# Will this change to a Trainium2 kernel pass its check?

The kernel runs 4 model parts in a row (deberta, vae, musicgen, opt350) on the 8 cores of one Trainium2 chip. It is written with Tile and Bass and kept as a source tree under src/, which a build step joins into one file. The check builds it, runs it in the instruction-level simulator with the race detector on, and compares the outputs with a reference. The source before the change passes.

## The change

~~~diff
--- a/src/musicgen/layer.py
+++ b/src/musicgen/layer.py
@@ -21,17 +21,18 @@
         else:
             nc.vector.tensor_scalar_mul(t[:], ps, scale)
         return t
+    def prepare(self):
+        nc = self.env.nc
+        self.weights.cols.turn()
+        self.mask, self.pick = self.buf("mask"), self.buf("pick")
+        causal_mask(self.env, self.mask, MASKED)
+        nc.gpsimd.memset(self.pick[:], 0.0)
+        nc.gpsimd.affine_select(out=self.pick[:], in_=self.pick[:], pattern=[[-1, NEXT]], compare_op=ALU.not_equal, fill=0.125, base=NEXT - T, channel_multiplier=1)
     def source(self):
-        env, nc = self.env, self.env.nc
-        self.weights.cols.turn()
+        env = self.env
         memt = transposed(env, self.buf("memT"), self.weights.mem, DM)
         self.ckt = self._copy("ckT", columns_product(env, self.w["ck"], memt, KM, T))
         self.cv = self._copy("cv", rows_product(env, self.w["cv"], memt, KM, T))
-        self.mask = self.buf("mask")
-        causal_mask(env, self.mask, MASKED)
-        self.pick = self.buf("pick")
-        nc.gpsimd.memset(self.pick[:], 0.0)
-        nc.gpsimd.affine_select(out=self.pick[:], in_=self.pick[:], pattern=[[-1, NEXT]], compare_op=ALU.not_equal, fill=0.125, base=NEXT - T, channel_multiplier=1)
     def take(self, odd_rows):
         mine, self.got = self.buf("mine"), self.buf("got")
         x = Spread(self.env, self.got[:], 64)
@@ -50,14 +51,16 @@
             normalize(self.env, halves[0], mean, rs, t[:, HALVES[0]])
         gained_transpose(self.env, t, T, KD // times, cols[f"g_{norm}"], cols[f"b_{norm}"], ht, times)
         return ht
-    def _add_output(self, weight, mt, x, name, warm):
+    def _add_output(self, weight, mt, x, name, meanwhile):
         env, nc = self.env, self.env.nc
         self.x.gather(self.all[:], mt[:])
         self.x.close()
         banks = [env.banks("a") for _ in HALVES]
         for ps, half in zip(banks, x):
             nc.tensor.matmul(ps[:], lhsT=env.consts.ident[:], rhs=half, start=True, stop=False)
-        env.consts.warm(env, warm)
+        env.tc.no_sync_barrier()
+        meanwhile()
+        env.tc.no_sync_barrier()
         y, stats = self.buf(name), RowStats(env, T, 2)
         for h, (ps, at) in enumerate(zip(banks, HALVES)):
             for r in range(KD):
@@ -66,7 +69,7 @@
         for ps, at in zip(banks, HALVES):
             nc.scalar.copy(out=y[:, at], in_=ps[:])
         return y, stats, [ps[:] for ps in banks]
-    def self_attention(self, warm):
+    def self_attention(self, meanwhile):
         env = self.env
         self._open()
         stats = RowStats(env, T, 1)
@@ -76,15 +79,15 @@
         kt = self._copy("kT", columns_product(env, self.w["k"], ht, KD, T), act=True)
         v = self._copy("v", rows_product(env, self.w["v"], ht, KD, T), act=True)
         mt = two_heads(env, self.buf, qt, kt, v, self.mask)
-        self.y, self.stats, self.ps = self._add_output("o", mt, (self.got[:], self.got[:]), "x1", warm)
-    def cross_attention(self, warm):
+        self.y, self.stats, self.ps = self._add_output("o", mt, (self.got[:], self.got[:]), "x1", meanwhile)
+    def cross_attention(self, meanwhile):
         env = self.env
         self._open()
         ht = self._transposed(self.stats, self.ps, "c")
         qt = self._copy("qT", columns_product(env, self.w["cq"], ht, KD, T), -SCALE)
         mt = two_heads(env, self.buf, qt, self.ckt, self.cv)
         env.nc.scalar.preload_act_table(ACT.Gelu_apprx_tanh)
-        self.y, self.stats, self.ps = self._add_output("co", mt, [self.y[:, at] for at in HALVES], "x2", warm)
+        self.y, self.stats, self.ps = self._add_output("co", mt, [self.y[:, at] for at in HALVES], "x2", meanwhile)
     def mlp(self):
         env, nc = self.env, self.env.nc
         self.parts24, part = self.buf("parts24"), self.buf("part24")
--- a/src/musicgen/plan.py
+++ b/src/musicgen/plan.py
@@ -30,8 +30,8 @@
     Buf("m_pick", (24,), BF, "m1", "m3"),
     Buf("m_part24", (KD * 24,), BF, "m3", "m3"),
     Buf("m_parts24", (8, KD * 24), BF, "m2", "o1"),
-    Buf("m_part", (D,), BF, "o1", "o2"),
-    Buf("m_parts", (8, OWN_D), BF, "o1", "o2"),
+    Buf("m_part", (D,), BF, "m3", "o2"),
+    Buf("m_parts", (8, OWN_D), BF, "m3", "o2"),
     Buf("m_own", (OWN_D,), BF, "o1", "o2"),
     Buf("m_y", (D,), BF, "o1", "o2"),
 ]
--- a/src/opt350/layer.py
+++ b/src/opt350/layer.py
@@ -56,7 +56,7 @@
         x.gather(got[:], mt[:])
         x.close()
         ps, self.x1 = self._start(self.xt, 0), self.buf("x1")
-        fill()
+        self.env.consts.warm(env, 3)
         self._norm(self._tiles("o", got, KD, KD, ps), "a", self.x1)
     def mlp(self, fill):
         env, nc = self.env, self.env.nc
--- a/src/schedule.py
+++ b/src/schedule.py
@@ -79,23 +79,30 @@
     y0_main = d.collect(d.main)
     v.attention(rest.step)
     m.take(v.odd_rows)
+    m.prepare()
     rest.drain()
     v.all_rows()
     y0_main.store()
-    m.source()
     hold(m.got[:])
     o.weights.output()
-    m.self_attention(9)
+    def first_wait():
+        m.source()
+        env.consts.warm(env, 4)
+    def second_wait():
+        o.keys()
+        env.consts.warm(env, 3)
+    m.self_attention(first_wait)
     y0_rest = d.collect(d.rest)
     hold(m.all[:])
     o.weights.mlp()
-    m.cross_attention(9)
+    m.cross_attention(second_wait)
     y0_rest.store()
     y1_all = v.collect()
     m.mlp()
-    o.keys()
+    rest.add(m.output())
+    rest.step(1)
     y1_all.store()
-    rest.add(m.output())
     o.attention(m.parts24, rest.step)
     o.mlp(rest.step)
+    rest.drain()
 
~~~

## Review

The diff moves the calls of source, keys and output in src/schedule.py and widens the lifetimes of m_part and m_parts in src/musicgen/plan.py. From the hunk in src/schedule.py: in what order do the stages run?

~~~text
$ cat -n src/schedule.py | sed -n '40,102p'
40	        env.banks = Banks(banks, ROLES)
41	        stages(env)
42	def stages(env):
43	    d, v, m, o = deberta.Layer(env), vae.Layer(env), musicgen.Layer(env), opt350.Layer(env)
44	    env.stream = Stream(env)
45	    d.load_first()
46	    env.consts = Consts(env)
47	    env.consts.warm(env, 8)
48	    hold = env.stream.hold
49	    d.project()
50	    d.attend()
51	    hold(d.mix_main[:])
52	    v.w.convs()
53	    v.w.projections()
54	    m.weights.outputs()
55	    d.main.attention_output(d.mix_main, d.own_main)
56	    v.prepare()
57	    d.main.up()
58	    rest = Filler(env.tc)
59	    rest.add(d.rest.attention_output(d.mix_rest, d.own_rest))
60	    d.main.down(rest.step)
61	    rest.drain()
62	    v.w.turn()
63	    v.share_first(d.main.t, d.cols["g_m"], d.cols["b_m"])
64	    rest.add(d.rest.mlp())
65	    d.main.result(v.xh[:, :, HALO : HALO + OWN], KC)
66	    rest.step(2)
67	    hold(v.got[:8])
68	    m.weights.source()
69	    v.first(rest.step)
70	    rest.step(2)
71	    hold(v.got[:8])
72	    m.weights.projections()
73	    v.second(rest.step)
74	    rest.add(v.w.turn_keys(), first=True)
75	    rest.step(5)
76	    hold(v.all[:])
77	    m.weights.mlp()
78	    o.weights.early()
79	    y0_main = d.collect(d.main)
80	    v.attention(rest.step)
81	    m.take(v.odd_rows)
82	    rest.drain()
83	    v.all_rows()
84	    y0_main.store()
85	    m.source()
86	    hold(m.got[:])
87	    o.weights.output()
88	    m.self_attention(9)
89	    y0_rest = d.collect(d.rest)
90	    hold(m.all[:])
91	    o.weights.mlp()
92	    m.cross_attention(9)
93	    y0_rest.store()
94	    y1_all = v.collect()
95	    m.mlp()
96	    o.keys()
97	    y1_all.store()
98	    rest.add(m.output())
99	    o.attention(m.parts24, rest.step)
100	    o.mlp(rest.step)
~~~

The stage order is at lines 85 to 100: source ran before self_attention, keys after mlp, and output after y1_all.store. Stage names are not shown in those lines. From the plan hunk: which lifetimes do mask, pick, memT, ckT, cv, m_part and m_parts have in src/musicgen/plan.py?

~~~text
$ cat -n src/musicgen/plan.py | sed -n '1,40p'
1	from src.common.arena import Buf
2	from src.common.env import BF, F32
3	from src.musicgen.config import D, DM, KD, KF, KM, OWN_D, OWN_FF, T
4	BUFFERS = [
5	    Buf("m_vec", (128,), BF, "v1", "m1"),
6	    Buf("m_vecT", (48,), F32, "m1", "m3"),
7	    Buf("m_mem", (DM,), BF, "v1", "m1"),
8	    Buf("m_memT", (KM, T), BF, "m1", "m1"),
9	    *(Buf(f"m_w_{n}", (KM, OWN_D), BF, "v1", "m1") for n in ("ck", "cv")),
10	    Buf("m_ckT", (T,), BF, "m1", "m2"),
11	    Buf("m_cv", (OWN_D,), BF, "m1", "m2"),
12	    *(Buf(f"m_w_{n}", (KD, OWN_D), BF, "v2", "m1") for n in "qkv"),
13	    Buf("m_w_cq", (KD, OWN_D), BF, "v2", "m2"),
14	    Buf("m_w_o", (KD, D), BF, "d_mlp", "m1"),
15	    Buf("m_w_co", (KD, D), BF, "d_mlp", "m2"),
16	    Buf("m_w_up", (KD, OWN_FF), BF, "v3", "m3"),
17	    Buf("m_w_down", (KF, D), BF, "v3", "o2"),
18	    Buf("m_mask", (T,), BF, "m1", "m1"),
19	    Buf("m_mine", (512,), BF, "v3", "m1"),
20	    Buf("m_got", (512,), BF, "v3", "m1"),
21	    Buf("m_x1", (D,), BF, "m1", "m2"),
22	    Buf("m_x2", (D,), BF, "m2", "o2"),
23	    Buf("m_t", (D,), BF, "m1", "m3"),
24	    Buf("m_hT", (KD, T), BF, "m1", "m3"),
25	    *(Buf(f"m_{n}", (T,), BF, "m1", "m2") for n in ("qT", "kT", "v", "mixT")),
26	    Buf("m_p", (2, T), F32, "m1", "m2"),
27	    *(Buf(f"m_{n}", (2, T), BF, "m1", "m2") for n in ("pb", "pT")),
28	    Buf("m_all", (8, T), BF, "m1", "m2", 2),
29	    Buf("m_hid", (KF, T), BF, "m3", "o2"),
30	    Buf("m_pick", (24,), BF, "m1", "m3"),
31	    Buf("m_part24", (KD * 24,), BF, "m3", "m3"),
32	    Buf("m_parts24", (8, KD * 24), BF, "m2", "o1"),
33	    Buf("m_part", (D,), BF, "o1", "o2"),
34	    Buf("m_parts", (8, OWN_D), BF, "o1", "o2"),
35	    Buf("m_own", (OWN_D,), BF, "o1", "o2"),
36	    Buf("m_y", (D,), BF, "o1", "o2"),
37	]
~~~

The stage order in src/schedule.py is known, but stage names such as m1, m3 and o1 in the diff are not yet tied to it. From the Buf lines of the plan hunk: where are Buf, the stage names and the placing of tiles defined across src/?

~~~text
$ grep -rnE 'Buf\(|STAGES|class .*(Arena|Buf|Filler|Banks|Spread|Consts)|def (buf|place|hold|warm|banks|turn|keys|output|early|step|drain|add)\b' src
src/opt350/layer.py:14:    def keys(self):
src/opt350/plan.py:6:    Buf("o_vec", (128,), BF, "v3", "m3"),
src/opt350/plan.py:7:    Buf("o_vecT", (56,), F32, "m2", "o2"),
src/opt350/plan.py:8:    *(Buf(f"o_w_{n}", (KD, 128), BF, "v3", "o1") for n in "qkv"),
src/opt350/plan.py:9:    Buf("o_kp", (B, 2 * E), BF, "v3", "m3"),
src/opt350/plan.py:10:    Buf("o_vp", (B, 2 * E), BF, "v3", "o1"),
src/opt350/plan.py:11:    Buf("o_kT", (B, S), BF, "m2", "o1"),
src/opt350/plan.py:12:    Buf("o_w_o", (KD, D), BF, "m1", "o1"),
src/opt350/plan.py:13:    Buf("o_w_up", (KD, OWN_FF), BF, "m2", "o2"),
src/opt350/plan.py:14:    Buf("o_w_down", (KF, D), BF, "m2", "o2"),
src/opt350/plan.py:15:    Buf("o_unfold", (B,), F32, "m2", "o1"),
src/opt350/plan.py:16:    Buf("o_ramp", (B,), F32, "m2", "o1"),
src/opt350/plan.py:17:    Buf("o_heads", (2, E), F32, "m2", "o1"),
src/opt350/plan.py:18:    Buf("o_xT", (KD, B), BF, "o1", "o1"),
src/opt350/plan.py:19:    *(Buf(f"o_{n}", (B,), F32, "o1", "o1") for n in ("kn", "vn", "new")),
src/opt350/plan.py:20:    Buf("o_qb", (B, 2), BF, "m2", "o1"),
src/opt350/plan.py:21:    Buf("o_rows", (2, D), BF, "m2", "o2"),
src/opt350/plan.py:22:    Buf("o_sT", (BH,), F32, "o1", "o1"),
src/opt350/plan.py:23:    Buf("o_sn", (B, 2), F32, "o1", "o1"),
src/opt350/plan.py:24:    *(Buf(f"o_{n}", (S + 1,), F32, "o1", "o1") for n in ("p", "pn")),
src/opt350/plan.py:25:    Buf("o_pT", (BH,), BF, "o1", "o1"),
src/opt350/plan.py:26:    Buf("o_last", (128,), F32, "o1", "o1"),
src/opt350/plan.py:27:    Buf("o_mixT", (B,), BF, "o1", "o1"),
src/opt350/plan.py:28:    Buf("o_all", (8, B), BF, "m3", "o1"),
src/opt350/plan.py:29:    Buf("o_c", (KD, B), F32, "o1", "o2"),
src/opt350/plan.py:30:    Buf("o_w", (KD, B), BF, "o1", "o2"),
src/opt350/plan.py:31:    Buf("o_x1", (KD, B), BF, "o1", "o2"),
src/opt350/plan.py:32:    Buf("o_u", (KF, B), F32, "o2", "o2"),
src/opt350/plan.py:33:    Buf("o_hid", (KF, B), BF, "o2", "o2"),
src/opt350/plan.py:34:    Buf("o_part", (KD * B,), BF, "o2", "o2"),
src/opt350/plan.py:35:    Buf("o_parts", (8, KD * B), BF, "o1", "o2"),
src/opt350/plan.py:36:    Buf("o_yT", (KD, B), BF, "o2", "o2"),
src/opt350/plan.py:37:    Buf("o_y", (D,), BF, "o2", "o2"),
src/opt350/weights.py:13:    def early(self):
src/opt350/weights.py:20:    def output(self):
src/stages.py:1:STAGES = ("d_in", "d_att", "d_mlp", "v1", "v2", "v3", "m1", "m2", "m3", "o1", "o2")
src/deberta/project.py:21:    def add(self, lo, n):
src/deberta/project.py:61:    def add(self, i):
src/deberta/plan.py:6:    Buf("d_x", (2, D), BF, "d_in", "d_in", 6),
src/deberta/plan.py:7:    Buf("d_xT", (KD, T), BF, "d_in", "d_att"),
(166 lines in all)
~~~

STAGES stands at src/stages.py:1; that list of 166 lines was cut and left the arena and Filler definitions unshown. Both m_mask (m1, m1) and m_pick (m1, m3) in src/musicgen/plan.py begin at m1, yet prepare would run before rest.drain. From the import at plan.py:1: which code in src/common decides placement, and which code steps the Filler?

~~~text
$ grep -rnE 'class |def ' src/common
src/common/products.py:2:def transposed(env, out, x, cols, rows=128):
src/common/products.py:9:def columns_product(env, w, ht, steps, n, cols=slice(0, 128), ps=None):
src/common/products.py:14:def rows_product(env, w, ht, steps, n, cols=slice(0, 128), ps=None):
src/common/products.py:19:def sum_parts(env, parts, cols):
src/common/arena.py:4:class Buf:
src/common/arena.py:5:    def __init__(self, name, cols, dtype, first, last, bufs=1):
src/common/arena.py:13:def place(bufs, stages, limit):
src/common/arena.py:31:def peaks(bufs, stages):
src/common/arena.py:34:class Arena:
src/common/arena.py:35:    def __init__(self, env, pool, bufs, stages, limit):
src/common/arena.py:40:    def __call__(self, name):
src/common/arena.py:43:class Banks:
src/common/arena.py:45:    def __init__(self, pool, roles):
src/common/arena.py:47:    def __call__(self, role, dtype=F32, cols=None):
src/common/stream.py:3:class Stream:
src/common/stream.py:4:    def __init__(self, env):
src/common/stream.py:8:    def load(self, tiles, copies, queue=None):
src/common/stream.py:16:    def hold(self, t):
src/common/stream.py:19:def rows_first(env, name, ap, queue=None):
src/common/stream.py:23:class Columns:
src/common/stream.py:24:    def __init__(self, env, name, rows):
src/common/stream.py:27:    def add(self, key, vec):
src/common/stream.py:33:    def add_halves(self, key, first, second):
src/common/stream.py:38:    def load(self, queue=None):
src/common/stream.py:40:    def turn(self):
src/common/stream.py:46:    def __getitem__(self, key):
src/common/counters.py:1:class Counter:
src/common/counters.py:2:    def __init__(self, tc, name):
src/common/counters.py:4:    def mark(self, inst):
src/common/counters.py:8:    def wait(self, engine, n):
src/common/counters.py:12:def done(counters, tiles, early=()):
src/common/routes.py:4:class Arm:
src/common/routes.py:5:    def __init__(self, arm):
src/common/routes.py:7:    def _peer(self, src, dst):
src/common/routes.py:9:    def to(self, dst):
src/common/routes.py:12:    def increments(self, src, dst):
src/common/routes.py:14:def arms(tc):
src/common/weave.py:2:class Filler:
src/common/weave.py:3:    def __init__(self, tc):
src/common/weave.py:5:    def add(self, pieces, first=False):
(86 lines in all)
~~~

The plan of musicgen fixes stages for each Buf but not addresses, and the definition list names place and Arena (src/common/arena.py:13 and 34) without their bodies. Following the import at src/musicgen/plan.py:1: how does src/common/arena.py place a Buf?

~~~text
$ cat -n src/common/arena.py | sed -n '1,60p'
1	from concourse import mybir
2	from src.common.env import F32
3	ALIGN = 32
4	class Buf:
5	    def __init__(self, name, cols, dtype, first, last, bufs=1):
6	        self.name, self.cols, self.dtype, self.bufs = name, tuple(cols), dtype, bufs
7	        self.first, self.last = first, last
8	        n = mybir.dt.size(dtype)
9	        for c in self.cols:
10	            n *= c
11	        self.slot = -(-n // ALIGN) * ALIGN
12	        self.size = self.slot * bufs
13	def place(bufs, stages, limit):
14	    at = {s: i for i, s in enumerate(stages)}
15	    span = {b.name: (at[b.first], at[b.last]) for b in bufs}
16	    assert len(span) == len(bufs), "two buffers share a name"
17	    order = sorted(bufs, key=lambda b: (-(b.size * (1 + span[b.name][1] - span[b.name][0])), -b.size, b.name))
18	    placed, offsets = [], {}
19	    for b in order:
20	        lo, hi = span[b.name]
21	        busy = sorted((o, o + n) for o, n, l, h in placed if l <= hi and lo <= h)
22	        offset = 0
23	        for a, z in busy:
24	            if a - offset >= b.size:
25	                break
26	            offset = max(offset, z)
27	        assert offset + b.size <= limit, f"no room for {b.name}: {b.size} bytes from {offset}, limit {limit}"
28	        placed.append((offset, b.size, lo, hi))
29	        offsets[b.name] = offset
30	    return offsets
31	def peaks(bufs, stages):
32	    at = {s: i for i, s in enumerate(stages)}
33	    return {s: sum(b.size for b in bufs if at[b.first] <= i <= at[b.last]) for i, s in enumerate(stages)}
34	class Arena:
35	    def __init__(self, env, pool, bufs, stages, limit):
36	        self.pool, self.env = pool, env
37	        self.bufs = {b.name: b for b in bufs}
38	        self.offsets = place(bufs, stages, limit)
39	        self.top = max(self.offsets[b.name] + b.size for b in bufs)
40	    def __call__(self, name):
41	        b = self.bufs[name]
42	        return self.pool.tile([128, *b.cols], b.dtype, name=name, offset=self.offsets[name], bufs=b.bufs)
43	class Banks:
44	    BANK = 2048
45	    def __init__(self, pool, roles):
46	        self.pool, self.roles = pool, roles
47	    def __call__(self, role, dtype=F32, cols=None):
48	        first, width, slots = self.roles[role]
49	        cols = cols or width * self.BANK // mybir.dt.size(dtype)
50	        return self.pool.tile([128, cols], dtype, name=f"ps_{role}", tag=f"ps_{role}", offset=first * self.BANK, bufs=slots)
~~~

place keeps apart only Bufs whose stage spans meet, at src/common/arena.py:20-26, and Arena.__call__ at line 42 opens a tile at a fixed offset; how an overlap is resolved is not shown there. Since prepare precedes rest.drain, the deberta rest pieces may hold bytes of m_mask or m_pick: which deberta Bufs live up to v3, from the plan file named in the earlier list?

~~~text
$ cat -n src/deberta/plan.py | sed -n '1,50p'
1	from src.common.arena import Buf
2	from src.common.env import BF, F32
3	from src.deberta.config import D, KD, KF, OWN_MAIN, OWN_REST, RT, T
4	from src.deberta.inputs import WA, WB, WR
5	BUFFERS = [
6	    Buf("d_x", (2, D), BF, "d_in", "d_in", 6),
7	    Buf("d_xT", (KD, T), BF, "d_in", "d_att"),
8	    *(Buf(f"d_w{n}", (KD, 192), BF, "d_in", "d_in") for n in "kv"),
9	    Buf("d_wq", (KD, 192), BF, "d_in", "d_att"),
10	    Buf("d_vec1", (128,), BF, "d_in", "d_in"),
11	    Buf("d_vec1T", (2,), F32, "d_in", "d_in"),
12	    Buf("d_bv", (128,), BF, "d_in", "d_in"),
13	    Buf("d_qtmp", (512,), F32, "d_in", "d_att"),
14	    Buf("d_neg", (1,), F32, "d_in", "d_att"),
15	    Buf("d_pick", (2,), F32, "d_in", "d_att"),
16	    Buf("d_kT", (T,), BF, "d_in", "d_att"),
17	    Buf("d_qa", (T,), BF, "d_in", "d_att"),
18	    Buf("d_qb", (640,), BF, "d_in", "d_att"),
19	    Buf("d_v", (RT, 2, 65), BF, "d_in", "d_att"),
20	    *(Buf(f"d_bias_{n}", (w,), BF, "d_in", "d_att") for n, w in (("a", WA), ("b", WB), ("r", WR))),
21	    Buf("d_s", (T,), F32, "d_att", "d_att", 2),
22	    Buf("d_p", (T,), BF, "d_att", "d_att", 2),
23	    Buf("d_pT", (T,), BF, "d_att", "d_att", 2),
24	    Buf("d_low", (2,), F32, "d_att", "d_att", 2),
25	    Buf("d_inv", (4,), F32, "d_att", "d_att"),
26	    Buf("d_mixn", (4, 64), BF, "d_att", "d_att", 2),
27	    Buf("d_send", (8, OWN_MAIN), BF, "d_att", "d_att"),
28	    Buf("d_send_rest", (8, OWN_REST), BF, "d_att", "d_att"),
29	    Buf("d_mix", (8, OWN_MAIN), BF, "d_att", "d_mlp"),
30	    Buf("d_mix_rest", (8, OWN_REST), BF, "d_att", "d_mlp"),
31	    Buf("d_own", (D,), BF, "d_in", "d_mlp"),
32	    Buf("d_own_rest", (D,), BF, "d_in", "d_mlp"),
33	    Buf("d_wo", (8, D), BF, "d_in", "d_mlp"),
34	    Buf("d_up", (KD, KF * 128), BF, "d_in", "v2"),
35	    Buf("d_down", (KF, D), BF, "d_in", "v3"),
36	    Buf("d_vec2", (128,), BF, "d_in", "d_att"),
37	    Buf("d_vec2T", (60,), F32, "d_att", "v3"),
38	    Buf("d_rows", (2, D), BF, "d_in", "d_mlp"),
39	    Buf("dm_t", (D,), BF, "d_mlp", "v1"),
40	    Buf("dm_x1T", (KD, OWN_MAIN), BF, "d_mlp", "d_mlp"),
41	    Buf("dm_hid", (KF, OWN_MAIN), BF, "d_mlp", "d_mlp"),
42	    Buf("dm_y", (D,), BF, "v1", "v3"),
43	    *(Buf(f"dr_{n}", (KD, OWN_REST), t, "d_mlp", "v3") for n, t in (("z", F32), ("c", F32), ("w", BF), ("x1T", BF), ("yT", BF))),
44	    Buf("dr_hid", (KF, OWN_REST), BF, "v1", "v3"),
45	    Buf("dr_y", (D,), BF, "v2", "m1"),
46	]
~~~

The bytes of an m1 tile are free only against stages that do not meet m1. What is left open is the semantics of overlap in pool.tile. From arena.py:42: where in lib/concourse does a tile pool handle overlap?

~~~text
$ grep -rnE 'offset.*overlap|overlap.*(tile|release)|def (tile|release|no_sync_barrier|add_release|_release)|no_sync_barrier' lib/concourse
(library or docs, not printed)
~~~

src/deberta/plan.py:34-35 ends d_up at v2 and d_down at v3, and the dr_ tiles of lines 43-44 live to v3, so m1 tiles m_vecT, m_mask and m_pick, opened by prepare before rest.drain, may share their bytes. tile_autobufs.py:3614 refers to a live-overlap error. From the Buf lists: which sizes do the config names give?

~~~text
$ grep -rnE 'Buf\("?.*"v_|Buf\(f"v_|Buf\("c_|^(D|DM|KD|KF|KM|OWN_D|OWN_FF|T|KD, .*|D, .*|T, .*|OWN_MAIN.*|B, .*|B|E|S|RT|WA|WB|WR|OWN_REST|HALO.*|OWN|BH|NEXT) ?=|^[A-Z_]+(, [A-Z_]+)* = |LIMIT|ROLES = ' src
src/opt350/config.py:1:B, D, E, S, FF = 24, 1024, 64, 128, 4096
src/opt350/config.py:2:KD = D // 128
src/opt350/config.py:3:OWN_FF = 512
src/opt350/config.py:4:KF = OWN_FF // 128
src/opt350/config.py:5:EPS = 1e-05
src/opt350/config.py:6:SCALE = 0.125
src/opt350/plan.py:4:BH = 2 * B
src/opt350/plan.py:5:BUFFERS = [
src/opt350/attention.py:3:BH = 2 * B
src/stages.py:1:STAGES = ("d_in", "d_att", "d_mlp", "v1", "v2", "v3", "m1", "m2", "m3", "o1", "o2")
src/main.py:3:PAIRS = ("core_a", "core_b")
src/main.py:4:ALL = ("core_a", "core_b", "hbm")
src/deberta/config.py:1:T, D, E, FF = 1280, 768, 64, 3072
src/deberta/config.py:2:KD, KF, RT = D // 128, FF // 128, T // 128
src/deberta/config.py:3:EPS = 1e-05
src/deberta/config.py:4:SCALE = 0.125
src/deberta/config.py:6:OWN_MAIN, OWN_REST = 128, 32
src/deberta/config.py:7:BIAS_W = 2559
src/deberta/inputs.py:5:WA, WB, WR = 2432, 1664, 1280
src/deberta/mlp.py:4:HALVES = (slice(0, 384), slice(384, 768))
src/deberta/mlp.py:5:PER = 4
src/deberta/plan.py:5:BUFFERS = [
src/deberta/rest.py:5:N = OWN_REST
src/deberta/attention.py:5:SPLIT = 4
src/musicgen/config.py:1:T, D, DM, E, FF = 128, 1024, 768, 64, 4096
src/musicgen/config.py:2:KD, KM = D // 128, DM // 128
src/musicgen/config.py:3:OWN_D, OWN_FF = 128, 512
src/musicgen/config.py:4:KF = OWN_FF // 128
src/musicgen/config.py:5:EPS = 1e-05
src/musicgen/config.py:6:SCALE = 0.125
src/musicgen/config.py:7:MASKED = 1.0e30
src/musicgen/layer.py:9:NEXT = 24
src/musicgen/layer.py:10:HALVES = (slice(0, 512), slice(512, 1024))
src/musicgen/plan.py:4:BUFFERS = [
src/vae/config.py:1:T, C, GROUPS = 1024, 512, 32
src/vae/config.py:2:KC = C // 128
src/vae/config.py:3:OWN = 128
src/vae/config.py:4:EPS = 1e-06
src/vae/config.py:5:SCALE = 0.044194174
src/vae/config.py:6:HALO = 2
(98 lines in all)
~~~

The configs give d_down 24*768*2 = 36864 bytes over six stages and o_w_o 8*1024*2 = 16384 bytes; Buf lines of vae stayed unprinted. Whether m_mask meets d_down depends on vae sizes, and what is left of rest at prepare depends on steps inside v.first, v.second and v.attention. The calls of these three stand at src/schedule.py:69-80: which Bufs and fill calls does src/vae hold?

~~~text
$ grep -rnE 'Buf\(|fill\(|step\(|yield|def |meanwhile' src/vae
src/vae/layer.py:12:    def __init__(self, env):
src/vae/layer.py:15:    def prepare(self):
src/vae/layer.py:22:    def _share(self, x, n, slot=0):
src/vae/layer.py:26:    def share_first(self, t, gain, bias):
src/vae/layer.py:35:    def _halo(self):
src/vae/layer.py:45:    def first(self, fill):
src/vae/layer.py:49:        fill(1, PE)
src/vae/layer.py:59:    def second(self, fill):
src/vae/layer.py:62:        fill(1, PE)
src/vae/layer.py:70:        def evacuate(o, ps):
src/vae/layer.py:79:    def attention(self, fill):
src/vae/layer.py:93:        fill(2, PE)
src/vae/layer.py:97:    def odd_rows(self, out):
src/vae/layer.py:103:    def all_rows(self):
src/vae/layer.py:109:    def collect(self):
src/vae/groups.py:5:    def __init__(self, env):
src/vae/groups.py:14:    def moments(self, x, out):
src/vae/groups.py:28:    def scale_shift(self, got, gain, bias):
src/vae/groups.py:47:    def __init__(self, env, x, a, b, h, width):
src/vae/groups.py:50:    def start(self, ends, masks):
src/vae/groups.py:58:    def tile(self, k):
src/vae/plan.py:5:    Buf("v_vec", (128,), BF, "d_att", "d_mlp"),
src/vae/plan.py:6:    Buf("v_vecT", (52,), F32, "d_mlp", "v3"),
src/vae/plan.py:7:    *(Buf(f"v_w_c1_{j}", (KC, C), BF, "d_att", "v1") for j in range(3)),
src/vae/plan.py:8:    *(Buf(f"v_w_c2_{j}", (KC, C), BF, "d_att", "v2") for j in range(3)),
src/vae/plan.py:9:    Buf("v_w_k", (KC, C), BF, "d_mlp", "v2"),
src/vae/plan.py:10:    *(Buf(f"v_w_{n}", (KC, C), BF, "d_mlp", "v3") for n in "qvo"),
src/vae/plan.py:11:    Buf("v_half", (4 * KC,), F32, "d_mlp", "v3"),
src/vae/plan.py:12:    Buf("v_first", (KC,), F32, "d_mlp", "v3"),
src/vae/plan.py:13:    Buf("v_group", (8,), F32, "d_att", "v3"),
src/vae/plan.py:14:    Buf("v_groupT", (128,), F32, "d_att", "v3"),
src/vae/plan.py:15:    Buf("v_xh", (KC + 2, OWN + 4), BF, "d_mlp", "v2"),
src/vae/plan.py:16:    Buf("v_moments", (2 * KC,), F32, "d_mlp", "v3", 2),
src/vae/plan.py:17:    *(Buf(f"v_out{n}", (2 * KC,), F32, "d_mlp", "v3") for n in (1, 2, 3)),
src/vae/plan.py:18:    *(Buf(f"v_got{n}", (8, 2 * KC), F32, "d_mlp", "v3") for n in (1, 2, 3)),
src/vae/plan.py:19:    Buf("v_edges", (C,), BF, "d_mlp", "v1"),
src/vae/plan.py:20:    Buf("v_th", (KC, OWN + 4), F32, "v1", "v2"),
src/vae/plan.py:21:    Buf("v_u", (KC, OWN + 4), F32, "v1", "v2"),
src/vae/plan.py:22:    Buf("v_h1", (KC, OWN + 4), BF, "v1", "v1"),
src/vae/plan.py:23:    Buf("v_y1", (KC, OWN + 2), F32, "v1", "v2"),
(70 lines in all)
~~~

src/vae/layer.py:49, 62 and 93 call fill with 1, 1 and 2; with schedule.py:66, 70 and 75 (2, 2, 5) that is 13 steps, some spent on turn_keys, before prepare. The vae Bufs through line 23 are shown, later ones not. From schedule.py:64: what pieces does d.rest.mlp hold, and which read d_down last?

~~~text
$ cat -n src/deberta/rest.py | sed -n '1,70p'
1	from src.common.env import ACT, ALU, BF
2	from src.common.norms import ColumnNorm
3	from src.common.weave import ANY, PE
4	from src.deberta.config import D, EPS, KD, KF, OWN_REST
5	N = OWN_REST
6	def at(j):
7	    return slice(128 * j, 128 * (j + 1))
8	class Rest:
9	    def __init__(self, env, w, cols):
10	        self.env, self.w, self.cols, self.buf = env, w, cols, lambda n: env.arena(f"dr_{n}")
11	    def _evacuate(self, ps, z, bias):
12	        b = self.cols[bias].unsqueeze(2).to_broadcast([128, KD, N])
13	        self.env.nc.vector.tensor_add(out=z[:], in0=ps[:, : KD * N].rearrange("p (k t) -> p k t", k=KD), in1=b)
14	    def _norm(self, z, which, out):
15	        norm = ColumnNorm(self.env, z, KD, N, EPS, self.buf("c"), self.buf("w"))
16	        norm.cast()
17	        yield ANY
18	        norm.center()
19	        yield ANY
20	        norm.root(self.cols[f"g_{which}"])
21	        yield ANY
22	        norm.scale(self.cols[f"b_{which}"], out[:])
23	    def _product(self, ps, j, terms):
24	        for i, (lhs, rhs) in enumerate(terms):
25	            self.env.nc.tensor.matmul(ps[:, N * j : N * (j + 1)], lhsT=lhs, rhs=rhs, start=i == 0, stop=i == len(terms) - 1)
26	    def attention_output(self, mix, x):
27	        w, ident, ps = self.w["wo"], self.env.consts.ident, self.env.banks("m")
28	        for j in range(KD):
29	            if j % 2 == 0:
30	                yield PE
31	            self._product(ps, j, [(x[:N, at(j)], ident[:N, :N]), *((w[:, r, at(j)], mix[:, r, :]) for r in range(8))])
32	        yield ANY
33	        z, self.x1 = self.buf("z"), self.buf("x1T")
34	        self._evacuate(ps, z, "b_o")
35	        yield from self._norm(z, "a", self.x1)
36	    def mlp(self):
37	        env, nc, x1, hid = self.env, self.env.nc, self.x1, self.buf("hid")
38	        for f0 in range(0, KF, 4):
39	            yield PE
40	            ps = env.banks("m")
41	            for i in range(4):
42	                for k in range(KD):
43	                    nc.tensor.matmul(ps[:, N * i : N * (i + 1)], lhsT=self.w["up"][:, k, at(f0 + i)], rhs=x1[:, k, :], start=k == 0, stop=k == KD - 1)
44	            for i in range(4):
45	                f = f0 + i
46	                nc.scalar.activation(out=hid[:, f, :], in_=ps[:, N * i : N * (i + 1)], func=ACT.Gelu_apprx_tanh, bias=self.cols["b_up"][:, f : f + 1], scale=1.0)
47	        ps = env.banks("r")
48	        for j in range(KD):
49	            yield PE
50	            self._product(ps, j, [(env.consts.ident[:], x1[:, j, :]), *((self.w["down"][:, k, at(j)], hid[:, k, :]) for k in range(KF))])
51	        yield ANY
52	        z, yt = self.buf("z"), self.buf("yT")
53	        self._evacuate(ps, z, "b_down")
54	        yield from self._norm(z, "m", yt)
55	        yield ANY
56	        ps = env.banks("t", BF, D)
57	        for k in range(KD):
58	            nc.tensor.transpose(ps[:N, at(k)], yt[:, k, :], env.consts.ident[:])
59	        self.y = self.buf("y")
60	        nc.vector.tensor_copy(out=self.y[:N, :], in_=ps[:N, :])
~~~

src/deberta/rest.py:38-50 yields six up pieces and six down pieces, lines 48-50 reading d_down; lines 51-60 follow. Of the steps before prepare, 2+1+2+1 clear the six up pieces; step(5) and fill(2) remain, shared with turn_keys named at schedule.py:74. Open: the bank roles for _add_output's a. Where does turn_keys yield, and what banks does src/vae open?

~~~text
$ grep -rnE 'yield|turn_keys|banks\(|"q\{|w_\{|for k in range\(KC|for .* in range\(2' src/vae
src/vae/layer.py:37:        ps = env.banks("t", BF, 4 * KC)
src/vae/layer.py:38:        for k in range(KC):
src/vae/layer.py:74:        halves = [(self.all[:, i].rearrange("p r k t -> p r (k t)"), xb[:, 2 * i : 2 * i + 2, :].rearrange("p k t -> p (k t)")) for i in range(2)]
src/vae/layer.py:85:        for k in range(KC):
src/vae/layer.py:99:        ps = env.banks("t", BF, C)
src/vae/layer.py:100:        for k in range(KC):
src/vae/layer.py:105:        ps = env.banks("t", BF, C)
src/vae/layer.py:106:        for k in range(KC):
src/vae/groups.py:18:        for k in range(KC):
src/vae/groups.py:20:        for k in range(KC):
src/vae/groups.py:25:        ps = env.banks("g")
src/vae/groups.py:38:        ps = env.banks("g")
src/vae/groups.py:40:        mean, rs = (ps[:, i : 2 * KC : 2] for i in range(2))
src/vae/groups.py:52:        for k in range(KC):
src/vae/plan.py:10:    *(Buf(f"v_w_{n}", (KC, C), BF, "d_mlp", "v3") for n in "qvo"),
src/vae/conv.py:3:    banks = [env.banks("m") for _ in range(KC)]
src/vae/conv.py:4:    for k in range(KC):
src/vae/attention.py:26:        ps = env.banks("t", BF, C)
src/vae/attention.py:27:        for k in range(KC):
src/vae/attention.py:37:    for h in range(2):
src/vae/attention.py:38:        ps = env.banks("m")
src/vae/attention.py:39:        for k in range(KC):
src/vae/attention.py:50:    nc, ident, pt, o = env.nc, env.consts.ident, env.arena("v_pT"), env.banks("g")
src/vae/attention.py:51:    for h in range(2):
src/vae/attention.py:52:        ps = env.banks("t", BF, 512)
src/vae/attention.py:64:    for h in range(2):
src/vae/attention.py:65:        ps = env.banks("t", BF, 256)
src/vae/attention.py:66:        for i in range(2):
src/vae/attention.py:69:        for i in range(2):
src/vae/weights.py:20:        self.w = {n: rows_first(env, f"v_w_{n}", ins[f"w_{n}"]) for n in "kqvo"}
src/vae/weights.py:21:    def turn_keys(self):
src/vae/weights.py:24:            yield ANY
src/vae/weights.py:25:            ps = env.banks("t", BF, C)
src/vae/weights.py:26:            for k in range(KC):
~~~

src/vae/weights.py:24 yields ANY in a loop whose count those lines do not show; vae opens banks t, m and g, while the role a of musicgen stays unseen. If the loop runs four times, three of six down pieces remain after fill(2). The plan lets m_mask and d_down share bytes. The live-overlap error is at lib/concourse/tile_autobufs.py:3614.

~~~text
$ cat -n lib/concourse/tile_autobufs.py | sed -n '3562,3640p'
(library or docs, not printed)
~~~

Still unread: Filler, the bank roles, the turn_keys loop count and the rest of vae's plan. Does the build refuse prepare before rest.drain as a cycle of waits?

## Verdict

1. prepare now opens m_vecT (likely, through cols.turn), m_mask and m_pick before rest.drain; before, source opened them after it (schedule.py:82-85).
2. arena.py:20-26 separates bytes only for stages that meet. d_down (deberta/plan.py:35) ends at v3, m_mask (musicgen/plan.py:18) begins at m1. By size times span d_down, 36864 bytes, is likely placed first, at 0. o_w_o (m1 to o1) then likely takes 0 to 16384 and o_w_up and o_w_down, likely from 16384, begin at m2, so m1-only tiles likely lie inside d_down's bytes.
3. rest.py:48-50 reads d_down in six PE pieces. Steps 2+1+2+1 clear the six up pieces. step(5) and fill(2) remain, shared with turn_keys (weights.py:21-26). With four turns, likely, three down pieces are left for drain.
4. m_mask then waits for a release of d_down that comes after it. If Filler sets order barriers, likely since it holds tc, memset and drain cannot swap: deadlock. This weighs most.
5. Open: whether the build reports it as an overlap error, tile_autobufs.py:3614, instead.
6. Open: source and keys between the a banks and their matmuls, as bank roles were not read; the v3 tiles of all_rows; output's first piece in m3, opening m_part and m_parts likely.

Forecast: deadlock.

## The check

~~~text
tile_stack_deberta_vae_musicgen_opt350.py: 38 modules, 1896 lines
E   concourse.bass_interp.DeadlockException: Deadlock detected!
E   Tile m_mask_6566 (needed by I-6568, InstMemset from src/common/heads.py:5) is waiting for a slot of tag 'offset=17920 bytes=256 bufs=1 align_bytes=32' of pool 'arena' (bufs=1); live tiles on the bytes of that tag's free slots: d_down_500.
E   If tiles on the same bytes must be live at the same time, give one of them other bytes, for example with offset= or a larger ring window.
Core 0 deadlocked waiting for tile slot m_mask_6566 (space=SB, bytes=32768, tag=Some("offset=17920 bytes=256 bufs=1 align_bytes=32_arena_98")) in I-6568
(cores stuck: [0]; every core's waits and its program are in check.log)
1 failed
~~~

## Finding the cause

The build stopped with a deadlock: m_mask at 17920 waits for bytes of d_down. Of the tiles that prepare opens, the diff names mask and pick. From the diff's hunks in src/musicgen/layer.py: what do prepare, source and _add_output open?

~~~text
$ cat -n src/musicgen/layer.py | sed -n '1,75p'
1	from src.common.env import ACT, ALU
2	from src.common.exchange import Exchange, Spread
3	from src.common.heads import causal_mask, two_heads
4	from src.common.norms import RowStats, gained_transpose, normalize, normalize_halves
5	from src.common.products import columns_product, rows_product, sum_parts, transposed
6	from src.common.weave import ANY
7	from src.musicgen.config import D, DM, EPS, KD, KF, KM, MASKED, OWN_D, SCALE, T
8	from src.musicgen.weights import Weights
9	NEXT = 24
10	HALVES = (slice(0, 512), slice(512, 1024))
11	class Layer:
12	    def __init__(self, env):
13	        self.env, self.weights = env, Weights(env)
14	        self.w, self.buf = self.weights.w, lambda n: env.arena(f"m_{n}")
15	    def _copy(self, name, ps, scale=None, act=False):
16	        t, nc = self.buf(name), self.env.nc
17	        if act:
18	            nc.scalar.activation(out=t[:], in_=ps, func=ACT.Copy, scale=scale or 1.0)
19	        elif scale is None:
20	            nc.vector.tensor_copy(out=t[:], in_=ps)
21	        else:
22	            nc.vector.tensor_scalar_mul(t[:], ps, scale)
23	        return t
24	    def prepare(self):
25	        nc = self.env.nc
26	        self.weights.cols.turn()
27	        self.mask, self.pick = self.buf("mask"), self.buf("pick")
28	        causal_mask(self.env, self.mask, MASKED)
29	        nc.gpsimd.memset(self.pick[:], 0.0)
30	        nc.gpsimd.affine_select(out=self.pick[:], in_=self.pick[:], pattern=[[-1, NEXT]], compare_op=ALU.not_equal, fill=0.125, base=NEXT - T, channel_multiplier=1)
31	    def source(self):
32	        env = self.env
33	        memt = transposed(env, self.buf("memT"), self.weights.mem, DM)
34	        self.ckt = self._copy("ckT", columns_product(env, self.w["ck"], memt, KM, T))
35	        self.cv = self._copy("cv", rows_product(env, self.w["cv"], memt, KM, T))
36	    def take(self, odd_rows):
37	        mine, self.got = self.buf("mine"), self.buf("got")
38	        x = Spread(self.env, self.got[:], 64)
39	        odd_rows(mine[:64, :])
40	        x.send(mine[:64, :])
41	    def _open(self):
42	        self.all = self.buf("all")
43	        self.x = Exchange(self.env, [self.all[:]])
44	    def _transposed(self, stats, halves, norm, times=1):
45	        mean, rs = stats.finish(EPS)
46	        self.env.consts.warm(self.env, 4)
47	        t, ht, cols = self.buf("t"), self.buf("hT"), self.weights.cols
48	        if times == 1:
49	            normalize_halves(self.env, halves, mean, rs, [t[:, at] for at in HALVES])
50	        else:
51	            normalize(self.env, halves[0], mean, rs, t[:, HALVES[0]])
52	        gained_transpose(self.env, t, T, KD // times, cols[f"g_{norm}"], cols[f"b_{norm}"], ht, times)
53	        return ht
54	    def _add_output(self, weight, mt, x, name, meanwhile):
55	        env, nc = self.env, self.env.nc
56	        self.x.gather(self.all[:], mt[:])
57	        self.x.close()
58	        banks = [env.banks("a") for _ in HALVES]
59	        for ps, half in zip(banks, x):
60	            nc.tensor.matmul(ps[:], lhsT=env.consts.ident[:], rhs=half, start=True, stop=False)
61	        env.tc.no_sync_barrier()
62	        meanwhile()
63	        env.tc.no_sync_barrier()
64	        y, stats = self.buf(name), RowStats(env, T, 2)
65	        for h, (ps, at) in enumerate(zip(banks, HALVES)):
66	            for r in range(KD):
67	                nc.tensor.matmul(ps[:], lhsT=self.all[:, r, :], rhs=self.w[weight][:, r, at], start=False, stop=r == KD - 1)
68	            stats.add(h, ps[:])
69	        for ps, at in zip(banks, HALVES):
70	            nc.scalar.copy(out=y[:, at], in_=ps[:])
71	        return y, stats, [ps[:] for ps in banks]
72	    def self_attention(self, meanwhile):
73	        env = self.env
74	        self._open()
75	        stats = RowStats(env, T, 1)
~~~

prepare opens vecT through cols.turn, mask and pick; source opens memT, ckT and cv between the two a banks of line 58 and their closing matmuls at 67. Those lines leave output unshown. Further down src/musicgen/layer.py: which tiles does output open?

~~~text
$ cat -n src/musicgen/layer.py | sed -n '76,135p'
76	        stats.add(0, self.got[:])
77	        ht = self._transposed(stats, [self.got[:]], "a", 2)
78	        qt = self._copy("qT", columns_product(env, self.w["q"], ht, KD, T), -SCALE)
79	        kt = self._copy("kT", columns_product(env, self.w["k"], ht, KD, T), act=True)
80	        v = self._copy("v", rows_product(env, self.w["v"], ht, KD, T), act=True)
81	        mt = two_heads(env, self.buf, qt, kt, v, self.mask)
82	        self.y, self.stats, self.ps = self._add_output("o", mt, (self.got[:], self.got[:]), "x1", meanwhile)
83	    def cross_attention(self, meanwhile):
84	        env = self.env
85	        self._open()
86	        ht = self._transposed(self.stats, self.ps, "c")
87	        qt = self._copy("qT", columns_product(env, self.w["cq"], ht, KD, T), -SCALE)
88	        mt = two_heads(env, self.buf, qt, self.ckt, self.cv)
89	        env.nc.scalar.preload_act_table(ACT.Gelu_apprx_tanh)
90	        self.y, self.stats, self.ps = self._add_output("co", mt, [self.y[:, at] for at in HALVES], "x2", meanwhile)
91	    def mlp(self):
92	        env, nc = self.env, self.env.nc
93	        self.parts24, part = self.buf("parts24"), self.buf("part24")
94	        x = Exchange(env, [self.parts24[:]])
95	        ht = self._transposed(self.stats, self.ps, "m")
96	        self.hid, sums = self.buf("hid"), env.banks("g")
97	        for n in range(KD):
98	            nc.tensor.matmul(sums[:, NEXT * n : NEXT * (n + 1)], lhsT=self.y[:, 128 * n : 128 * (n + 1)], rhs=self.pick[:], start=n == 0, stop=False)
99	        for f0 in (0, 2):
100	            ps = env.banks("m")
101	            for f in (f0, f0 + 1):
102	                columns_product(env, self.w["up"], ht, KD, T, slice(128 * f, 128 * (f + 1)), ps[:, T * (f - f0) : T * (f - f0 + 1)])
103	            nc.scalar.activation(out=self.hid[:, f0 : f0 + 2, :].rearrange("p f t -> p (f t)"), in_=ps[:, : 2 * T], func=ACT.Gelu_apprx_tanh)
104	        nc.scalar.preload_act_table(ACT.Exp)
105	        for n in range(KD):
106	            for f in range(KF):
107	                nc.tensor.matmul(sums[:, NEXT * n : NEXT * (n + 1)], lhsT=self.w["down"][:, f, 128 * n : 128 * (n + 1)], rhs=self.hid[:, f, T - NEXT : T], start=False, stop=n == KD - 1 and f == KF - 1)
108	        nc.vector.tensor_copy(out=part[:], in_=sums[:, : KD * NEXT])
109	        x.gather(self.parts24[:], part[:])
110	        x.close()
111	    def output(self):
112	        env, nc = self.env, self.env.nc
113	        yield ANY
114	        part, parts = self.buf("part"), self.buf("parts")
115	        x = Exchange(env, [parts[:]], stream="y2")
116	        for at in HALVES:
117	            ps = rows_product(env, self.w["down"], self.hid, KF, T, at)
118	            nc.vector.scalar_tensor_tensor(out=part[:, at], in0=self.y[:, at], scalar=0.125, in1=ps, op0=ALU.mult, op1=ALU.add)
119	        x.scatter(parts[:], part[:])
120	        x.close()
121	        yield ANY
122	        out = self.buf("y")
123	        full = out[:].rearrange("p (r c) -> p r c", r=8)
124	        x = Exchange(env, [full], stream="y2")
125	        own = self._copy("own", sum_parts(env, parts, OWN_D))
126	        x.gather(full, own[:])
127	        x.close()
128	        yield ANY
129	        nc.sync.dma_start(out=env.outs[2], in_=out[:])
~~~

The a role's bank window is undefined in what was printed. From src/common/arena.py:46-50 and layer.py:58: where is ROLES set?

~~~text
$ grep -rnE 'ROLES|limit|env\.banks\(|^    "?[a-z]+"?: ?\(|no_sync_barrier|LIMIT' src
src/opt350/layer.py:32:        nc, ps = self.env.nc, self.env.banks("a")
src/opt350/layer.py:39:        first, ps = ps is None, self.env.banks("a") if ps is None else ps
src/opt350/layer.py:77:        ps = env.banks("t", BF, D)
src/opt350/attention.py:8:        ps = env.banks("t", BF, 8 * S)
src/opt350/attention.py:29:    ps = env.banks("m")
src/opt350/attention.py:36:    s = env.banks("a")
src/opt350/attention.py:48:    tp = env.banks("a")
src/opt350/attention.py:52:    o = env.banks("m")
src/opt350/attention.py:57:    pl = env.banks("a")
src/deberta/mlp.py:14:            ps = self.env.banks("a")
src/deberta/mlp.py:38:            ps = self.env.banks("m")
src/deberta/mlp.py:52:        ps = env.banks("t", BF, D)
src/deberta/project.py:6:    ps = env.banks("t", BF, D)
src/deberta/project.py:11:    ps = env.banks("m")
src/deberta/project.py:62:        ps = self.env.banks("m")
src/deberta/rest.py:27:        w, ident, ps = self.w["wo"], self.env.consts.ident, self.env.banks("m")
src/deberta/rest.py:40:            ps = env.banks("m")
src/deberta/rest.py:47:        ps = env.banks("r")
src/deberta/rest.py:56:        ps = env.banks("t", BF, D)
src/deberta/attention.py:15:        self.wide, self.narrow = [env.banks("sa"), env.banks("sa")], env.banks("sb")
src/deberta/attention.py:16:        self.early, self.late, self.acc = env.banks("t", BF), env.banks("t", BF), env.banks("o")
src/musicgen/layer.py:58:        banks = [env.banks("a") for _ in HALVES]
src/musicgen/layer.py:61:        env.tc.no_sync_barrier()
src/musicgen/layer.py:63:        env.tc.no_sync_barrier()
src/musicgen/layer.py:96:        self.hid, sums = self.buf("hid"), env.banks("g")
src/musicgen/layer.py:100:            ps = env.banks("m")
src/vae/layer.py:37:        ps = env.banks("t", BF, 4 * KC)
src/vae/layer.py:99:        ps = env.banks("t", BF, C)
src/vae/layer.py:105:        ps = env.banks("t", BF, C)
src/vae/groups.py:25:        ps = env.banks("g")
src/vae/groups.py:38:        ps = env.banks("g")
src/vae/conv.py:3:    banks = [env.banks("m") for _ in range(KC)]
src/vae/attention.py:26:        ps = env.banks("t", BF, C)
src/vae/attention.py:38:        ps = env.banks("m")
src/vae/attention.py:50:    nc, ident, pt, o = env.nc, env.consts.ident, env.arena("v_pT"), env.banks("g")
src/vae/attention.py:52:        ps = env.banks("t", BF, 512)
src/vae/attention.py:65:        ps = env.banks("t", BF, 256)
src/vae/weights.py:25:            ps = env.banks("t", BF, C)
src/schedule.py:19:ROLES = {
src/schedule.py:20:    "t": (0, 1, 2),
(68 lines in all)
~~~

The three tiles of prepare all begin at m1 by plan. Filler, built with tc at schedule.py:58 and listed at src/common/weave.py:2, decides whether the drain pieces are ordered behind prepare. How does its step order pieces, and what do ANY and PE restrict?

~~~text
$ cat -n src/common/weave.py | sed -n '1,40p'
1	PE, ANY = "pe", "any"
2	class Filler:
3	    def __init__(self, tc):
4	        self.tc, self.queue, self.kind = tc, [], None
5	    def add(self, pieces, first=False):
6	        self.queue.insert(0 if first else len(self.queue), [pieces, next(pieces)])
7	    def step(self, n=1, kind=ANY):
8	        self.tc.no_sync_barrier()
9	        while n > 0 and self.queue and (kind == ANY or self.queue[0][1] == PE):
10	            n -= 1
11	            self.queue[0][1] = next(self.queue[0][0], None)
12	            if self.queue[0][1] is None:
13	                self.queue.pop(0)
14	        self.tc.no_sync_barrier()
15	    def drain(self):
16	        self.step(1 << 30)
~~~

The output named m_mask_6566 and d_down_500 alone. check.log holds the whole output, so the scheduler may list further tiles. What does check.log name as waiting?

~~~text
$ grep -rnE 'waiting for|m_vecT|m_pick|d_down' check.log
4:Core 0, ins I-6571, InstRegisterMove from src/common/heads.py:6 deadlocked waiting for instruction I-6568, InstMemset from src/common/heads.py:5 to start in instruction I-6571
5:Core 0, ins I-6569, InstTensorScalarAffineSelect from src/common/heads.py:6 deadlocked waiting for instruction I-6568, InstMemset from src/common/heads.py:5 to complete in instruction I-6569
6:Core 0, ins I-6569, InstTensorScalarAffineSelect from src/common/heads.py:6 deadlocked waiting for instruction I-6571, InstRegisterMove from src/common/heads.py:6 to start in instruction I-6569
7:Core 0, ins I-6572, InstMemset from src/musicgen/layer.py:29 deadlocked waiting for instruction I-6569, InstTensorScalarAffineSelect from src/common/heads.py:6 to start in instruction I-6572
8:Core 0, ins I-6575, InstRegisterMove from src/musicgen/layer.py:30 deadlocked waiting for instruction I-6572, InstMemset from src/musicgen/layer.py:29 to start in instruction I-6575
9:Core 0, ins I-6573, InstTensorScalarAffineSelect from src/musicgen/layer.py:30 deadlocked waiting for instruction I-6572, InstMemset from src/musicgen/layer.py:29 to complete in instruction I-6573
10:Core 0, ins I-6573, InstTensorScalarAffineSelect from src/musicgen/layer.py:30 deadlocked waiting for instruction I-6575, InstRegisterMove from src/musicgen/layer.py:30 to start in instruction I-6573
11:Core 0, ins I-6576, InstTileBarrier from src/common/weave.py:8 deadlocked waiting for instruction I-6569, InstTensorScalarAffineSelect from src/common/heads.py:6 to start in instruction I-6576
12:Core 0, ins I-6576, InstTileBarrier from src/common/weave.py:8 deadlocked waiting for instruction I-6573, InstTensorScalarAffineSelect from src/musicgen/layer.py:30 to start in instruction I-6576
13:Core 0, ins I-6576, InstTileBarrier from src/common/weave.py:8 deadlocked waiting for instruction I-6571, InstRegisterMove from src/common/heads.py:6 to start in instruction I-6576
14:Core 0, ins I-6576, InstTileBarrier from src/common/weave.py:8 deadlocked waiting for instruction I-6575, InstRegisterMove from src/musicgen/layer.py:30 to start in instruction I-6576
15:Core 0, ins I-6576, InstTileBarrier from src/common/weave.py:8 deadlocked waiting for instruction I-6568, InstMemset from src/common/heads.py:5 to start in instruction I-6576
16:Core 0, ins I-6576, InstTileBarrier from src/common/weave.py:8 deadlocked waiting for instruction I-6572, InstMemset from src/musicgen/layer.py:29 to start in instruction I-6576
17:Core 0, ins I-6577, InstMatmult from src/deberta/rest.py:25 deadlocked waiting for instruction I-6576, InstTileBarrier from src/common/weave.py:8 to start in instruction I-6577
18:Core 0, ins I-6578, InstMatmult from src/deberta/rest.py:25 deadlocked waiting for instruction I-6577, InstMatmult from src/deberta/rest.py:25 to start in instruction I-6578
[cut]
~~~

The check's message has the memset at heads.py:5 wait for d_down; check.log:15 has the barrier of weave.py:8 wait for that memset, and check.log:17 has a matmul of rest.py:25 wait for the barrier. The role windows were cut off at schedule.py:20. Does the role a share banks with those of rest?

~~~text
$ cat -n src/schedule.py | sed -n '14,42p'
14	from src.vae import layer as vae
15	from src.vae.config import HALO, KC, OWN
16	from src.vae.plan import BUFFERS as VAE
17	SMALL_SLOTS = 4
18	ARENA_BYTES = 188 * 1024
19	ROLES = {
20	    "t": (0, 1, 2),
21	    "o": (2, 1, 1),
22	    "sb": (3, 1, 1),
23	    "sa": (4, 2, 2),
24	    "a": (2, 1, 2),
25	    "g": (2, 1, 1),
26	    "r": (3, 1, 1),
27	    "m": (4, 1, 4),
28	    "w": (4, 1, 4),
29	}
30	def run_all(env):
31	    tc = env.tc
32	    with (
33	        tc.tile_pool(name="small", bufs=SMALL_SLOTS) as small,
34	        tc.tile_pool(name="arena", bufs=1) as arena,
35	        tc.tile_pool(name="banks", bufs=1, space=MemoryType.PSUM) as banks,
36	        tc.manual_schedule(),
37	    ):
38	        env.small_pool = small
39	        env.arena = Arena(env, arena, [*buffers(STAGES[0], STAGES[-1]), *DEBERTA, *VAE, *MUSICGEN, *OPT350], STAGES, ARENA_BYTES)
40	        env.banks = Banks(banks, ROLES)
41	        stages(env)
42	def stages(env):
~~~

Filler sets barriers at weave.py:8 and 14 around its pieces, so the order of prepare and drain is fixed. second_wait calls o.keys within m2, between the a banks. From src/opt350/layer.py:14: which tiles does keys open itself, and does the plan start them by m2?

~~~text
$ cat -n src/opt350/layer.py | sed -n '8,60p'
8	def spread(v, tiles):
9	    return v.unsqueeze(2).to_broadcast([128, tiles, B])
10	class Layer:
11	    def __init__(self, env):
12	        self.env, self.weights = env, Weights(env)
13	        self.w, self.buf = self.weights.w, lambda n: env.arena(f"o_{n}")
14	    def keys(self):
15	        self.v = self.weights.v
16	        self.v.turn()
17	        self.kt = transpose_keys(self.env, self.weights.kp)
18	        self.tables = constants(self.env)
19	        self.qb = self.buf("qb")
20	        self.env.nc.gpsimd.memset(self.qb[:], 0.0)
21	    def _new_token(self, name, w, bias):
22	        t = self.buf(name)
23	        ps = columns_product(self.env, self.w[w], self.xt, KD, B)
24	        self.env.nc.vector.tensor_scalar(out=t[:], in0=ps, scalar1=self.v[bias], scalar2=None, op0=ALU.add)
25	        return t
26	    def _queries(self):
27	        ps = columns_product(self.env, self.w["q"], self.xt, KD, B)
28	        for h in range(2):
29	            at = slice(E * h, E * (h + 1))
30	            self.env.nc.vector.tensor_scalar(out=self.qb[at, :, h], in0=ps[at, :], scalar1=self.v["b_q"][at, :], scalar2=-SCALE, op0=ALU.add, op1=ALU.mult)
31	    def _start(self, x, row):
32	        nc, ps = self.env.nc, self.env.banks("a")
33	        for n in range(KD):
34	            at = ps[:, B * n : B * (n + 1)]
35	            nc.tensor.matmul(at, lhsT=self.weights.rows[0:1, row, 128 * n : 128 * (n + 1)], rhs=self.env.consts.row[0:1, :B], start=n == 0, stop=False)
36	            nc.tensor.matmul(at, lhsT=self.env.consts.ident[:], rhs=x[:, n, :], start=False, stop=False)
37	        return ps
38	    def _tiles(self, w, x, steps, tiles, ps=None):
39	        first, ps = ps is None, self.env.banks("a") if ps is None else ps
40	        for n in range(tiles):
41	            for k in range(steps):
42	                start, stop = first and n == k == 0, (n, k) == (tiles - 1, steps - 1)
43	                self.env.nc.tensor.matmul(ps[:, B * n : B * (n + 1)], lhsT=self.w[w][:, k, 128 * n : 128 * (n + 1)], rhs=x[:, k, :], start=start, stop=stop)
44	        return ps[:, : tiles * B].rearrange("p (k b) -> p k b", k=tiles)
45	    def _norm(self, z, norm, out):
46	        n = ColumnNorm(self.env, z, KD, B, EPS, self.buf("c"), self.buf("w"))
47	        n.run(self.v[f"g_{norm}"], self.v[f"b_{norm}"], out[:])
48	    def attention(self, parts, fill):
49	        env, nc = self.env, self.env.nc
50	        self.xt, got = self.buf("xT"), self.buf("all")
51	        x = Exchange(env, [got[:]])
52	        nc.vector.tensor_copy(out=self.xt[:].rearrange("p k b -> p (k b)"), in_=sum_parts(env, parts, KD * B))
53	        self._queries()
54	        kn, vn = self._new_token("kn", "k", "b_k"), self._new_token("vn", "v", "b_v")
55	        mt = attend(env, self.tables, self.qb, kn, vn, self.kt, self.weights.vp)
56	        x.gather(got[:], mt[:])
57	        x.close()
58	        ps, self.x1 = self._start(self.xt, 0), self.buf("x1")
59	        self.env.consts.warm(env, 3)
60	        self._norm(self._tiles("o", got, KD, KD, ps), "a", self.x1)
~~~

ROLES at schedule.py:24-28 place a in banks 2 and 3, g in 2, r in 3 and m in 4 to 7; keys at opt350/layer.py:14-20 opens qb, which the plan starts at m2, while the tiles of its helpers stay unseen. The tiles of prepare are used in v3 but planned from m1. Does starting all three at v3 clear the cycle?

The message names m_mask, 256 bytes at offset 17920, waiting for d_down_500. The change put m.prepare() ahead of rest.drain() in src/schedule.py. prepare opens mask (musicgen/layer.py:27) and the memset at heads.py:5 needs its bytes. The plan keeps m_mask to m1 and d_down to v3 (deberta/plan.py:35), so arena.py:21 lets them share bytes. The matmuls at rest.py:25, for the down pieces of rest.py:48-50, still read d_down, and drain issues them behind the barrier of weave.py:8. check.log:15-17 shows the barrier waiting for the memset and a matmul waiting for the barrier, so d_down is never released. m_pick and m_vecT, also opened in prepare, carry the same m1 start. The change widened m_part and m_parts but not these three.

~~~diff
--- a/src/musicgen/plan.py
+++ b/src/musicgen/plan.py
@@ -3,7 +3,7 @@
 from src.musicgen.config import D, DM, KD, KF, KM, OWN_D, OWN_FF, T
 BUFFERS = [
     Buf("m_vec", (128,), BF, "v1", "m1"),
-    Buf("m_vecT", (48,), F32, "m1", "m3"),
+    Buf("m_vecT", (48,), F32, "v3", "m3"),
     Buf("m_mem", (DM,), BF, "v1", "m1"),
     Buf("m_memT", (KM, T), BF, "m1", "m1"),
     *(Buf(f"m_w_{n}", (KM, OWN_D), BF, "v1", "m1") for n in ("ck", "cv")),
@@ -15,7 +15,7 @@
     Buf("m_w_co", (KD, D), BF, "d_mlp", "m2"),
     Buf("m_w_up", (KD, OWN_FF), BF, "v3", "m3"),
     Buf("m_w_down", (KF, D), BF, "v3", "o2"),
-    Buf("m_mask", (T,), BF, "m1", "m1"),
+    Buf("m_mask", (T,), BF, "v3", "m1"),
     Buf("m_mine", (512,), BF, "v3", "m1"),
     Buf("m_got", (512,), BF, "v3", "m1"),
     Buf("m_x1", (D,), BF, "m1", "m2"),
@@ -27,7 +27,7 @@
     *(Buf(f"m_{n}", (2, T), BF, "m1", "m2") for n in ("pb", "pT")),
     Buf("m_all", (8, T), BF, "m1", "m2", 2),
     Buf("m_hid", (KF, T), BF, "m3", "o2"),
-    Buf("m_pick", (24,), BF, "m1", "m3"),
+    Buf("m_pick", (24,), BF, "v3", "m3"),
     Buf("m_part24", (KD * 24,), BF, "m3", "m3"),
     Buf("m_parts24", (8, KD * 24), BF, "m2", "o1"),
     Buf("m_part", (D,), BF, "m3", "o2"),
~~~

With the three tiles planned from v3, the arena should give them bytes apart from d_down and every other v3 tile, so the memset should start and the barrier should pass. The build likely completes and the check likely passes. The remaining risk is the early output piece or keys in its new place.

~~~text
tile_stack_deberta_vae_musicgen_opt350.py: 38 modules, 1896 lines
Relative error of output 0 in the simulator: 3.900e-03
Relative error of output 1 in the simulator: 4.738e-03
Relative error of output 2 in the simulator: 5.710e-03
Relative error of output 3 in the simulator: 1.147e-02
1 passed
~~~

The fix was run again with one part left out at a time (lines of the changed kernel):
- src/musicgen/plan.py:6: not needed, the check passes without it.
- src/musicgen/plan.py:18: needed; without it: E   concourse.bass_interp.DeadlockException: Deadlock detected!
- src/musicgen/plan.py:30: not needed, the check passes without it.

What is left of the fix, which passes:

~~~diff
--- a/src/musicgen/plan.py
+++ b/src/musicgen/plan.py
@@ -15,7 +15,7 @@
     Buf("m_w_co", (KD, D), BF, "d_mlp", "m2"),
     Buf("m_w_up", (KD, OWN_FF), BF, "v3", "m3"),
     Buf("m_w_down", (KF, D), BF, "v3", "o2"),
-    Buf("m_mask", (T,), BF, "m1", "m1"),
+    Buf("m_mask", (T,), BF, "v3", "m1"),
     Buf("m_mine", (512,), BF, "v3", "m1"),
     Buf("m_got", (512,), BF, "v3", "m1"),
     Buf("m_x1", (D,), BF, "m1", "m2"),
~~~

## Why

The change puts m.prepare(), which opens m_mask, ahead of rest.drain() in src/schedule.py, while src/musicgen/plan.py still starts m_mask at m1 and src/deberta/plan.py ends d_down at v3, so src/common/arena.py:21 lets them share bytes. The build stopped with m_mask at offset 17920 waiting for d_down. check.log:15 and 17 show the barrier from weave.py:8 waiting for the memset at heads.py:5, and a matmul from rest.py:25 waiting for that barrier; the down pieces at rest.py:48-50 read d_down. Starting m_mask alone at v3 made the check pass, with m_vecT and m_pick left at m1.

In these runs, m_mask planned from m1 failed when opened before the drain whose pieces still read d_down, and held when opened after that drain or when planned from v3.

Read before the verdict: src/schedule.py:40-102, src/musicgen/plan.py:1-40, src/common/arena.py:1-60, src/deberta/plan.py:1-50, src/deberta/rest.py:1-70, lib/concourse/tile_autobufs.py:3562-3640.
